# Will this change to a Trainium2 kernel pass its check?

The kernel runs 3 model parts in a row (tinyllama, hgrn, minicpm2) on the 8 cores of one Trainium2 chip. It is written with Tile and Bass and kept as a source tree under src/, which a build step joins into one file. The check builds it, runs it in the instruction-level simulator with the race detector on, and compares the outputs with a reference. The source before the change passes.

## The change

~~~diff
--- a/src/common/arena.py
+++ b/src/common/arena.py
@@ -3,6 +3,7 @@
 F32, BF16 = mybir.dt.float32, mybir.dt.bfloat16
 EPS = 1e-6
 RA, RB, RC, RD = (24576 * i for i in range(4))
+RAT, RBT, RDT = RA + 23040, RB + 23040, RD + 15360
 RXS, RX = 4, 6144
 RX0 = 4 * 24576
 TXR = RX0 + RXS * RX
@@ -12,28 +13,31 @@
 W0 = Y0 + 12288
 E0 = W0 + 16896
 C0 = E0 + 8448
-BYTES = C0 + 12928
+Z0 = C0 + 12928
+BYTES = Z0 + 1280
+HT, WT = H0 + 12288, W0 + 13824
 TABLE = {
     "rx": (RX0, [128, RXS, 3072], BF16),
     "txr": (TXR, [128, 4608], BF16),
     "t_qkv": (RA, [128, 16, 384], BF16),
-    "t_kv": (RD, [128, 2, 16, 64], BF16),
     "t_o": (RA + 12288, [128, 16, 256], BF16),
     "t_gate": (RB, [128, 16, 704], BF16),
     "t_up": (RC, [128, 16, 704], BF16),
+    "t_kv": (RD, [128, 2, 16, 64], BF16),
     "t_down": (RD, [128, 6, 2048], BF16),
-    "h_yuf": (RB, [128, 3, 12, 192], BF16),
-    "h_o": (RB + 13824, [96, 2, 1536], BF16),
-    "h_gate": (RC, [128, 12, 512], BF16),
-    "h_up": (RC + 12288, [128, 12, 512], BF16),
-    "h_down": (RD, [128, 4, 1536], BF16),
-    "m_kraw": (RA, [128, 5, 24, 64], BF16),
-    "m_qkv": (RA + 15360, [128, 12, 320], BF16),
-    "m_up": (RA, [128, 12, 480], BF16),
-    "m_v": (RB, [128, 5, 24, 64], BF16),
-    "m_o": (RB + 15360, [64, 3, 1536], BF16),
-    "m_gate": (RD + 12288, [128, 12, 480], BF16),
-    "m_down": (RC, [128, 4, 1536], BF16),
+    "h_yuf": (RA, [128, 3, 12, 192], BF16),
+    "h_o": (RA + 13824, [96, 2, 1536], BF16),
+    "h_gate": (H0, [128, 12, 512], BF16),
+    "h_up": (Y0, [128, 12, 512], BF16),
+    "h_down": (X0, [128, 4, 1536], BF16),
+    "m_kraw": (RB, [128, 24, 5, 64], BF16),
+    "m_qkv": (RB + 15360, [128, 12, 320], BF16),
+    "kT": (RC, [128, 12, 640], BF16),
+    "m_o": (RC + 15360, [64, 3, 1536], BF16),
+    "m_v": (RD, [128, 24, 5, 64], BF16),
+    "m_gate": (RA, [128, 12, 480], BF16),
+    "m_up": (RA + 11520, [128, 12, 480], BF16),
+    "m_down": (RB, [128, 4, 1536], BF16),
     "xt": (X0, [128, 3, 2048], BF16),
     "hT": (H0, [128, 16, 384], BF16),
     "junk": (Y0, [128, 2048], BF16),
@@ -52,7 +56,7 @@
     "tu": (W0 + 12288, [128, 2, 192], F32),
     "x1": (W0 + 13824, [128, 2, 384], F32),
     "rxa": (W0 + 3072, [128, 2304], BF16),
-    "hx": (Y0, [128, 2, 12, 192], BF16),
+    "hx": (RDT, [128, 2, 12, 192], BF16),
     "zf": (W0, [96, 2, 192], F32),
     "tf": (W0 + 1536, [96, 2, 192], F32),
     "keep": (W0 + 3072, [96, 2, 192], F32),
@@ -60,7 +64,7 @@
     "trail": (W0 + 6144, [96, 2, 2, 192], F32),
     "zy": (W0 + 9216, [96, 2, 192], F32),
     "ty": (W0 + 10752, [96, 2, 192], F32),
-    "ts": (Y0 + 9216, [96, 2, 2, 192], BF16),
+    "ts": (RAT, [96, 2, 2, 192], BF16),
     "raw2": (E0, [128, 2, 3, 96], BF16),
     "own2": (E0 + 1152, [128, 2, 3, 96], F32),
     "own2g": (E0 + 3456, [128, 2, 3, 96], F32),
@@ -93,36 +97,35 @@
     "rb": (C0 + 9824, [128, 2, 192], F32),
     "sq": (C0 + 11360, [128, 384], BF16),
     "diag": (C0 + 12128, [96, 2, 96], F32),
-    "xr": (X0, [128, 8, 72], F32),
-    "x3": (X0 + 2304, [128, 288], BF16),
-    "h3": (X0 + 2880, [128, 288], BF16),
-    "x4": (X0 + 3456, [128, 288], F32),
-    "qkv3": (X0 + 4608, [24, 5, 64], F32),
-    "new3": (X0 + 5888, [24, 5, 64], BF16),
-    "rope3": (X0 + 6528, [24, 4, 128], F32),
-    "qblk": (X0 + 8576, [128, 940], BF16),
-    "p3": (X0 + 10464, [72, 641], BF16),
-    "tg3": (Y0, [128, 96], F32),
-    "th3": (Y0 + 384, [128, 96], F32),
-    "tw3": (Y0 + 768, [128, 96], F32),
-    "tu3": (Y0 + 1152, [128, 96], F32),
-    "hid3": (Y0 + 1536, [128, 4, 24], BF16),
-    "tx3": (Y0 + 1728, [128, 2, 288], BF16),
-    "pT3": (Y0 + 2880, [128, 5, 72], BF16),
-    "pick": (Y0 + 3616, [24, 72], BF16),
-    "vexp": (Y0 + 3776, [72, 128], BF16),
-    "diag3": (Y0 + 4032, [72, 72], BF16),
-    "mixT": (Y0 + 4192, [64, 3, 24], BF16),
-    "knew": (Y0 + 4352, [128, 12], BF16),
-    "trig3": (Y0 + 4384, [24, 2, 32], BF16),
-    "top3": (Y0 + 4512, [72, 3], F32),
-    "r3": (Y0 + 4544, [24, 4], F32),
-    "diag24": (Y0 + 4576, [24, 24], F32),
-    "rb24": (Y0 + 4672, [128, 2, 24], F32),
-    "sq3": (Y0 + 4864, [128, 288], BF16),
-    "y2": (Y0 + 5440, [128, 288], BF16),
-    "rows2": (Y0 + 6016, [24, 1536], BF16),
-    "kT": (H0, [128, 12, 640], BF16),
+    "xr": (RDT, [128, 8, 72], F32),
+    "x3": (RDT + 2304, [128, 288], BF16),
+    "h3": (RDT + 2880, [128, 288], BF16),
+    "x4": (RDT + 3456, [128, 288], F32),
+    "qkv3": (RDT + 4608, [24, 5, 64], F32),
+    "rows2": (RDT + 4608, [24, 1536], BF16),
+    "new3": (RDT + 5888, [24, 5, 64], BF16),
+    "rope3": (RDT + 6560, [24, 4, 128], F32),
+    "qblk": (WT, [128, 940], BF16),
+    "pT3": (WT + 1888, [128, 5, 72], BF16),
+    "mixT": (WT + 2624, [64, 3, 24], BF16),
+    "pick": (WT + 2784, [24, 72], BF16),
+    "p3": (HT, [72, 641], BF16),
+    "tg3": (HT + 1312, [128, 96], F32),
+    "th3": (HT + 1696, [128, 96], F32),
+    "tw3": (HT + 2080, [128, 96], F32),
+    "tu3": (HT + 2464, [128, 96], F32),
+    "hid3": (HT + 2848, [128, 4, 24], BF16),
+    "tx3": (RBT, [128, 2, 288], BF16),
+    "vexp": (RBT + 1152, [72, 128], BF16),
+    "sq3": (Z0, [128, 288], BF16),
+    "y2": (Z0, [128, 288], BF16),
+    "diag3": (Z0 + 576, [72, 72], BF16),
+    "knew": (Z0 + 736, [128, 12], BF16),
+    "trig3": (Z0 + 768, [24, 2, 32], BF16),
+    "top3": (Z0 + 896, [72, 3], F32),
+    "r3": (Z0 + 928, [24, 4], F32),
+    "diag24": (Z0 + 960, [24, 24], F32),
+    "rb24": (Z0 + 1056, [128, 2, 24], F32),
 }
 def open_all(nc, base, psum):
     m = SimpleNamespace(ps=psum)
--- a/src/common/consts.py
+++ b/src/common/consts.py
@@ -32,15 +32,17 @@
     pool.wait_ge(k.s.vz, 3)
     for h in range(2):
         pool.tensor_tensor(out=m.parity[:, h : h + 1], in0=m.diag[0:8, h, 0:1], in1=m.diag[0:8, h, 1:2], op=ALU.add).then_inc(cst, 1)
-def vectors(k, nd):
+def first(k):
     nc, m, s = k.nc, k.m, k.s
-    nc.scalar.dma_start(out=m.g0[:], in_=k.ins["tinyllama_g_a"][:].rearrange("(p k) -> p k", p=128)).then_inc(s.vin, 16)
+    nc.scalar.dma_start(out=m.g0[:], in_=k.ins["tinyllama_g_a"][:].rearrange("(p k) -> p k", p=128)).then_inc(s.g0, 16)
     nc.scalar.wait_ge(s.vz, 1)
     for key, (row, rows) in VEC.items():
         v = k.ins[key]
         nc.scalar.dma_start(out=m.vraw[row : row + rows, 0 : v.shape[0] // rows], in_=v[:].rearrange("(r n) -> r n", r=rows)).then_inc(s.vin, 16)
-    nc.tensor.wait_ge(s.cst, READY)
-    nc.tensor.wait_ge(s.vin, 16 * (len(VEC) + 1))
+def vectors(k, nd):
+    nc, m, s = k.nc, k.m, k.s
+    nc.tensor.wait_ge(s.vin, 16 * len(VEC))
+    nc.tensor.wait_ge(s.eD, nd - 2)
     pt = bank(m, nd % 3, BF16)[:, 0:64]
     nc.tensor.transpose(pt, m.vraw[:], m.ident[0:64, 0:64]).then_inc(s.fD, 1)
     nc.vector.wait_ge(s.fD, nd + 1)
--- a/src/common/ffn.py
+++ b/src/common/ffn.py
@@ -11,11 +11,13 @@
     nc, m, s = k.nc, k.m, k.s
     tok = rb[0].shape[1]
     def step(q):
-        (*weights, n), (j, i) = pairs[q // 2], divmod(q, 2)
+        (*weights, n, loaded), (j, i) = pairs[q // 2], divmod(q, 2)
         u, w = u0 + j, (u0 + j) % 2
         def fill(t):
             for wait in ready if q == 0 else ():
                 nc.tensor.wait_ge(*wait)
+            if i == 0 and loaded:
+                nc.tensor.wait_ge(*loaded)
             nc.tensor.wait_ge(s.eD, t - 2)
             for b in range(nb):
                 op = nc.tensor.matmul(bank(m, t % 3)[0:n, 0:tok], weights[i](b), x(b), start=b == 0, stop=b == nb - 1)
--- a/src/common/sems.py
+++ b/src/common/sems.py
@@ -1,9 +1,9 @@
 from types import SimpleNamespace
 from src.common.arena import RXS
-LDS = 16
+LDS = 18
 NAMES = (
     *("fD", "eD", "fA", "eA"),
-    *("cst", "vz", "vin", "cred"),
+    *("cst", "vz", "vin", "g0", "cred"),
     *("trig", "own", "kv", "sq", "ms", "rstd", "rope", "mx", "rcp", "nm", "pv", "mixed"),
     *("pay", "sqd", "powd", "dgd", "th", "tw", "hid"),
     *("hx", "tf", "rec", "ts", "ownd"),
--- a/src/common/stream.py
+++ b/src/common/stream.py
@@ -1,4 +1,4 @@
-DMAS = (4, 4, 4, 4, 4, 5, 4, 4, 4, 4, 4, 4, 5, 4, 4, 4)
+DMAS = (4, 4, 4, 4, 4, 4, 4, 4, 4, 4, 4, 4, 4, 4, 4, 4, 4, 4)
 def fetch(k, n, parts, *after):
     sp = k.nc.sync
     assert len(parts) == DMAS[n]
--- a/src/hgrn/feed.py
+++ b/src/hgrn/feed.py
@@ -3,9 +3,9 @@
 def hidden(k, c, u, piece, rb):
     m, s = k.m, k.s
     rx = exchange.view(k, piece, 288)
-    pairs = [(*[lambda b, t=t, j=j: t[:, b, 128 * j : 128 * j + 128] for t in (m.h_gate, m.h_up)], 128) for j in range(STEPS)]
+    pairs = [(*[lambda b, t=t, j=j: t[:, b, 128 * j : 128 * j + 128] for t in (m.h_gate, m.h_up)], 128, None) for j in range(STEPS)]
     hid = lambda j: m.hid[:, j, 192 * c : 192 * c + 192]
-    ready = [exchange.arrived(k, piece), stream.loaded(k, 9)]
+    ready = [exchange.arrived(k, piece), stream.loaded(k, 8), stream.loaded(k, 9)]
     return ffn.hidden(k, u, pairs, lambda b: block(rx, b), NB, (m.rb[:, c], lambda: (s.eA, rb())), hid, ready)
 def down(k, c, nd, na, u, sent, turns=TURNS):
     m, s = k.m, k.s
@@ -18,7 +18,7 @@
     rx = exchange.view(k, piece, 288)
     x = lambda b: rx[:, 2 * (b // 3) + 1, 96 * (b % 3) + 72 : 96 * (b % 3) + 96]
     gate, up = (lambda b, j, t=t: t[:, b, 128 * j : 128 * j + 128] for t in (m.h_gate, m.h_up))
-    nd = ffn.thin(k, nd, 0, NB, x, gate, up, (m.rb[:, 1, 168:192], (s.eA, rb)), [exchange.arrived(k, piece), stream.loaded(k, 9)])
+    nd = ffn.thin(k, nd, 0, NB, x, gate, up, (m.rb[:, 1, 168:192], (s.eA, rb)), [exchange.arrived(k, piece), stream.loaded(k, 8), stream.loaded(k, 9)])
     weights = lambda i, b: m.h_down[:, i, 128 * b : 128 * b + 128]
     return ffn.thin_sums(k, nd, STEPS, lambda i: m.hid3[:, i, :], weights, m.tx3[:, 0], [(s.tn, 3), stream.loaded(k, 10)])
 
--- a/src/hgrn/gates.py
+++ b/src/hgrn/gates.py
@@ -8,9 +8,10 @@
     at = VEC["hgrn_b_f"][0]
     both = k.m.vec[0:96, at : at + 2]
     k.nc.vector.tensor_scalar(out=k.m.bias[:], in0=both, scalar1=0.5, scalar2=0.75, op0=ALU.mult, op1=ALU.add).then_inc(k.s.rec, 1)
-def gain(k, c, rx, arrived):
+def gain(k, c, rx, arrived, read):
     nc, m, s = k.nc, k.m, k.s
     nc.vector.wait_ge(*arrived)
+    nc.vector.wait_ge(s.fA, read)
     for b in range(NB):
         x = rx[:, b // 2, 192 * (b % 2) : 192 * (b % 2) + 192]
         nc.vector.tensor_scalar(out=m.hx[:, c, b, :], in0=x, scalar1=column(k, "hgrn_g_a", b), scalar2=None, op0=ALU.mult).then_inc(s.hx, 1)
@@ -23,7 +24,7 @@
     def fill(q, w):
         def write(t):
             if q == 0:
-                nc.tensor.wait_ge(*stream.loaded(k, 7))
+                nc.tensor.wait_ge(*stream.loaded(k, 6))
             nc.tensor.wait_ge(s.eD, t - 2)
             for i in range(2):
                 for b in range(NB):
--- a/src/hgrn/mix.py
+++ b/src/hgrn/mix.py
@@ -4,6 +4,6 @@
     m, s = k.m, k.s
     weights = lambda i, b: m.h_o[:, i, 128 * b : 128 * b + 128]
     parts = m.txr[:, 2304 * c : 2304 * c + 2304]
-    ready = [(s.ts, c + 1), stream.loaded(k, 8)]
+    ready = [(s.ts, c + 1), stream.loaded(k, 7)]
     return ffn.down(k, nd, na, TURNS, 2, lambda i: m.ts[:, c, i, :], weights, lambda p: unit_place(parts, p), ready, sent)
 
--- a/src/hgrn/plan.py
+++ b/src/hgrn/plan.py
@@ -5,17 +5,18 @@
     m, ins = k.m, k.ins
     w = [blocks(ins[f"hgrn_w_{x}"], 0, 12) for x in "yuf"]
     parts = [(m.h_yuf[:, 2], w[2]), (m.h_yuf[:, 1], w[1]), *halves(m.h_yuf[:, 0], ins["hgrn_w_y"], 12)]
-    stream.fetch(k, 7, parts, *after)
+    stream.fetch(k, 6, parts, *after)
 def o(k):
     w = k.ins["hgrn_w_o"]
-    stream.fetch(k, 8, [(k.m.h_o[:, i, 768 * h : 768 * h + 768], w[96 * i : 96 * i + 96, 768 * h : 768 * h + 768]) for i in range(2) for h in range(2)])
-def gate_up(k):
-    stream.fetch(k, 9, halves(k.m.h_gate, k.ins["hgrn_w_mgate"], 12) + halves(k.m.h_up, k.ins["hgrn_w_mup"], 12))
+    stream.fetch(k, 7, [(k.m.h_o[:, i, 768 * h : 768 * h + 768], w[96 * i : 96 * i + 96, 768 * h : 768 * h + 768]) for i in range(2) for h in range(2)])
+def gate_up(k, *after):
+    stream.fetch(k, 8, stream.quarters(k.m.h_gate, k.ins["hgrn_w_mgate"], 12), *after)
+    stream.fetch(k, 9, stream.quarters(k.m.h_up, k.ins["hgrn_w_mup"], 12))
 def down(k, *after):
     stream.fetch(k, 10, stream.quarters(k.m.h_down, k.ins["hgrn_w_mdown"], 4), *after)
 def own(k, c, rx, arrived):
-    sp = k.nc.sync
-    sp.wait_ge(*arrived)
-    src = rx.rearrange("p s (j t) -> p (s j) t", j=2)[:, bass.ds((k.pid // 2) * 3, 3), bass.ds((k.pid % 2) * 96, 96)]
-    sp.dma_start(out=k.m.raw2[:, c], in_=src).then_inc(k.s.raw[c], 16)
+    q, pid = k.nc.scalar, k.pid_act
+    q.wait_ge(*arrived)
+    src = rx.rearrange("p s (j t) -> p (s j) t", j=2)[:, bass.ds((pid // 2) * 3, 3), bass.ds((pid % 2) * 96, 96)]
+    q.dma_start(out=k.m.raw2[:, c], in_=src).then_inc(k.s.raw[c], 16)
 
--- a/src/main.py
+++ b/src/main.py
@@ -10,7 +10,7 @@
     return {**t_config.SHARDS, **h_config.SHARDS, **m_config.SHARDS}
 def tile_stack_tinyllama_hgrn_minicpm2_kernel(tc, ins, outs):
     nc = tc.nc
-    k = SimpleNamespace(nc=nc, tc=tc, ins=ins, pid=nc.sync.partition_id(), s=sems.open_all(tc))
+    k = SimpleNamespace(nc=nc, tc=tc, ins=ins, pid=nc.sync.partition_id(), pid_act=nc.scalar.partition_id(), s=sems.open_all(tc))
     y0d = [nc.dram_tensor(f"y0d{c}", [8, 96, 512], BF16) for c in range(2)]
     y1d = [nc.dram_tensor(f"y1d{c}", [8, 96, 384], BF16) for c in range(2)]
     base = (nc.sbuf_base + 31) // 32 * 32
--- a/src/minicpm2/attend.py
+++ b/src/minicpm2/attend.py
@@ -46,13 +46,14 @@
     nc.tensor.wait_ge(s.m3, 5)
     nc.tensor.wait_ge(s.eD, nd)
     nc.tensor.wait_ge(s.eA, expanded)
-    nc.tensor.wait_ge(*stream.loaded(k, 12))
+    nc.tensor.wait_ge(*stream.loaded(k, 13))
     nc.tensor.matmul(ps, m.vexp[:], m.diag3[:], start=True, stop=False, skip_group_check=True)
     for j in range(PAIRS):
         for i in range(BLK):
-            last = j == PAIRS - 1 and i == BLK - 1
-            w = m.m_v[:, i, 2 * j : 2 * j + 2, :].rearrange("p b e -> p (b e)")
-            op = nc.tensor.matmul(ps[:, 6 * j : 6 * j + 6], w, m.pT3[:, i, 6 * j : 6 * j + 6], start=False, stop=last, skip_group_check=True)
+            for half in range(2):
+                at = 6 * j + 3 * half
+                out = ps[64 * half : 64 * half + 64, at : at + 3]
+                op = nc.tensor.matmul(out, m.m_v[:, 2 * j + half, i, :], m.pT3[:, i, at : at + 3], start=False, stop=i == BLK - 1, skip_group_check=True)
     op.then_inc(s.fD, 1)
     view = ps.rearrange("p (j h g) -> p h g j", h=2, g=G)
     nc.vector.wait_ge(s.fD, nd + 1)
--- a/src/minicpm2/feed.py
+++ b/src/minicpm2/feed.py
@@ -6,17 +6,17 @@
 def output(k, nd, mixed):
     m, s = k.m, k.s
     weights = lambda i, b: m.m_o[:, i, 128 * b : 128 * b + 128]
-    return ffn.thin_sums(k, nd, G, lambda i: m.mixT[:, i, :], weights, m.tx3[:, 1], [(s.eD, mixed), stream.loaded(k, 13)])
+    return ffn.thin_sums(k, nd, G, lambda i: m.mixT[:, i, :], weights, m.tx3[:, 1], [(s.eD, mixed), stream.loaded(k, 14)])
 def hidden(k, nd, rb):
     nc, m, s = k.nc, k.m, k.s
     x = lambda b: m.h3[:, 24 * b : 24 * b + 24]
     gate, up = (lambda b, j, t=t: t[:, b, HIDDEN[j] : HIDDEN[j] + 128] for t in (m.m_gate, m.m_up))
-    ready = [(s.m3, 6), stream.loaded(k, 11), stream.loaded(k, 14)]
+    ready = [(s.m3, 6), stream.loaded(k, 15), stream.loaded(k, 16)]
     nd = ffn.thin(k, nd, 1, NB, x, gate, up, (m.rb24[:, 0], (s.eA, rb)), ready)
     nc.vector.wait_ge(s.tn, 6)
     nc.vector.memset(m.hid3[0:32, 3, :], 0.0).then_inc(s.m3, 1)
     weights = lambda i, b: m.m_down[:, i, 128 * b : 128 * b + 128]
-    return ffn.thin_sums(k, nd, 4, lambda i: m.hid3[:, i, :], weights, m.tx3[:, 0], [(s.m3, 8), stream.loaded(k, 15)], (s.sent3, 16))
+    return ffn.thin_sums(k, nd, 4, lambda i: m.hid3[:, i, :], weights, m.tx3[:, 0], [(s.m3, 8), stream.loaded(k, 17)], (s.sent3, 16))
 def close(k, nd):
     nc, m, s = k.nc, k.m, k.s
     v = nc.vector
--- a/src/minicpm2/keys.py
+++ b/src/minicpm2/keys.py
@@ -6,10 +6,11 @@
 def pair(k, j, na):
     nc, m, s = k.nc, k.m, k.s
     pt = bank(m, 3 + na % 3, BF16)[:, 0:640]
-    nc.tensor.wait_ge(*stream.loaded(k, 5))
+    nc.tensor.wait_ge(*stream.loaded(k, 11))
     nc.tensor.wait_ge(s.eA, na - 2)
     for i in range(BLK):
-        op = nc.tensor.transpose(pt[:, 128 * i : 128 * i + 128], m.m_kraw[:, i, 2 * j : 2 * j + 2, :].rearrange("p b e -> p (b e)"), m.ident[:])
+        for half in range(2):
+            op = nc.tensor.transpose(pt[64 * half : 64 * half + 64, 128 * i : 128 * i + 128], m.m_kraw[:, 2 * j + half, i, :], m.ident[:])
     op.then_inc(s.fA, 1)
     nc.scalar.wait_ge(s.fA, na + 1)
     nc.scalar.activation(out=m.kT[:, j, :], in_=pt, func=ACTF.Copy).then_inc(s.eA, 1)
--- a/src/minicpm2/plan.py
+++ b/src/minicpm2/plan.py
@@ -5,25 +5,25 @@
     for i, key in enumerate(("cos", "sin")):
         k.nc.sync.dma_start(out=k.m.trig3[:, i], in_=k.ins[f"minicpm2_{key}"][0:1, :].to_broadcast([24, 32])).then_inc(k.s.trig3, 16)
 def _past(tile, past):
-    rows = past[:, 0, :, :].rearrange("b (p k) e -> p k b e", k=BLK)
-    return [(tile[:, i], rows[:, i]) for i in range(BLK)]
+    rows = past[:, 0, :, :].rearrange("b (p k) e -> p b (k e)", k=BLK)
+    flat = tile[:].rearrange("p b k e -> p b (k e)")
+    return [(flat[:, 6 * i : 6 * i + 6], rows[:, 6 * i : 6 * i + 6]) for i in range(4)]
 def keys(k, *after):
-    stream.fetch(k, 5, _past(k.m.m_kraw, k.ins["minicpm2_k_past"]), *after)
+    stream.fetch(k, 11, _past(k.m.m_kraw, k.ins["minicpm2_k_past"]), *after)
 def qkv(k):
     m, ins = k.m, k.ins
     parts = halves(m.m_qkv[:, :, 0:192], ins["minicpm2_w_q"], 12)
     parts += [(m.m_qkv[:, :, at : at + 64], blocks(ins[f"minicpm2_{key}"], 0, 12)) for at, key in ((192, "w_k"), (256, "w_v"))]
-    stream.fetch(k, 6, parts)
-def gate(k):
-    stream.fetch(k, 11, quarters(k.m.m_gate, k.ins["minicpm2_w_gate"], 12))
+    stream.fetch(k, 12, parts)
 def values(k, *after):
-    stream.fetch(k, 12, _past(k.m.m_v, k.ins["minicpm2_v_past"]), *after)
+    stream.fetch(k, 13, _past(k.m.m_v, k.ins["minicpm2_v_past"]), *after)
 def o(k):
     w = k.ins["minicpm2_w_o"][:, :].rearrange("(g e) n -> e g n", g=3)
-    stream.fetch(k, 13, [(k.m.m_o[:, :, 384 * i : 384 * i + 384], w[:, :, 384 * i : 384 * i + 384]) for i in range(4)])
-def up(k, *after):
-    stream.fetch(k, 14, quarters(k.m.m_up, k.ins["minicpm2_w_up"], 12), *after)
+    stream.fetch(k, 14, [(k.m.m_o[:, :, 384 * i : 384 * i + 384], w[:, :, 384 * i : 384 * i + 384]) for i in range(4)])
+def gate_up(k, *after):
+    stream.fetch(k, 15, quarters(k.m.m_gate, k.ins["minicpm2_w_gate"], 12), *after)
+    stream.fetch(k, 16, quarters(k.m.m_up, k.ins["minicpm2_w_up"], 12))
 def down(k, *after):
     w = k.ins["minicpm2_w_down"]
-    stream.fetch(k, 15, [(k.m.m_down[:, i], w[at : at + 128, :]) for i, at in enumerate(HIDDEN)], *after)
+    stream.fetch(k, 17, [(k.m.m_down[:, i], w[at : at + 128, :]) for i, at in enumerate(HIDDEN)], *after)
 
--- a/src/minicpm2/project.py
+++ b/src/minicpm2/project.py
@@ -7,7 +7,7 @@
     nc, m, s = k.nc, k.m, k.s
     ps = bank(m, nd % 3)[0:24, 0:320]
     nc.tensor.wait_ge(s.m3, 1)
-    nc.tensor.wait_ge(*stream.loaded(k, 6))
+    nc.tensor.wait_ge(*stream.loaded(k, 12))
     nc.tensor.wait_ge(s.eD, nd - 2)
     for b in range(NB):
         op = nc.tensor.matmul(ps, m.h3[:, 24 * b : 24 * b + 24], m.m_qkv[:, b, :], start=b == 0, stop=b == NB - 1)
--- a/src/schedule.py
+++ b/src/schedule.py
@@ -22,10 +22,13 @@
     t_plan.qkv(k)
     t_plan.small(k)
     t_plan.o(k)
-    t_plan.gate_up(k)
-    e0 = consts.vectors(k, 0)
+    t_plan.gate_up(k, 0)
+    t_plan.gate_up(k, 1)
+    consts.first(k)
     embed.pack(k)
+    e0 = 0
     nd, na = embed.run(k, e0), 0
+    nd = consts.vectors(k, nd)
     seen, exped, turned = {}, {}, {}
     def step(u):
         nonlocal nd, na
@@ -48,7 +51,6 @@
             seen[t - 1] = nd
     nd = project.flip(k, 2, nd)
     seen[2] = nd
-    t_plan.down(k, (s.kv, 34), exchange.arrived(k, 1))
     for u in range(15):
         step(u)
         if u == 10:
@@ -90,8 +92,12 @@
         exchange.gather(k, 2 + c, m.txp[:, c], s.sent[c])
         exchange.let_go(k, c)
         sums(c, 192, 2, 1 + c, 0)()
-    m_plan.keys(k, (s.fD, nd))
-    m_plan.qkv(k)
+    t_plan.gate_up(k, 2, exchange.arrived(k, 3))
+    t_plan.down(k, (s.kv, 34))
+    h_plan.gates(k, (s.fD, nd))
+    h_plan.o(k)
+    h_plan.gate_up(k, exchange.arrived(k, 1))
+    h_plan.down(k)
     def key(j):
         def run():
             nonlocal na
@@ -113,18 +119,14 @@
         pool.wait_ge(s.eA, na)
         exchange.scatter(k, 4 + c, m.txr[:, 0:3072].rearrange("p (s f) -> p s f", s=8), s.sentr[0])
         exchange.let_go(k, 2 + c)
-    downed = na
-    for j in range(12):
-        key(j)()
-    turned = na
-    h_plan.gates(k, (s.fD, gated))
-    h_plan.o(k)
-    h_plan.gate_up(k)
-    h_plan.down(k, (s.fA, downed))
-    m_plan.gate(k)
+    fed = na
+    m_plan.keys(k, (s.fD, gated))
+    m_plan.qkv(k)
+    m_plan.values(k, (s.fA, na), exchange.arrived(k, 7))
+    m_plan.o(k)
     gates.biases(k)
     for c in range(2):
-        gates.gain(k, c, exchange.view(k, 6 + c, 384), exchange.arrived(k, 6 + c))
+        gates.gain(k, c, exchange.view(k, 6 + c, 384), exchange.arrived(k, 6 + c), fed)
         h_plan.own(k, c, exchange.view(k, 6 + c, 384), exchange.arrived(k, 6 + c))
         steps = gates.steps(k, c, rb(c))
         steps[1:1] = [root(c, 32, 6, 1536, 2 + c)]
@@ -136,7 +138,9 @@
         nd = pipeline.run(nd, steps)
         if c == 0:
             sums(1, 192, 2, 4, 16)()
-        merge.prepare(k, c)
+            for j in range(12):
+                key(j)()
+            turned = na
     for c in range(2):
         nd, na = h_mix.run(k, c, nd, na, (s.sentr[0], 32))
         pool.wait_ge(s.eD, nd)
@@ -146,13 +150,13 @@
         exchange.let_go(k, 6 + c)
     nd0, na0 = nd, na
     for c in range(2):
+        merge.prepare(k, c)
         nd = pipeline.run(nd, [merge.mixed(k, c, 8 + c, 48, summed, 2 + c)])
         sums(c, 96, 3, 5 + c, 32)()
     merge.residual(k, nd)
-    m_plan.values(k, (s.fA, na0), (s.eD, nd0))
-    m_plan.o(k)
     m_plan.small(k)
-    m_plan.up(k, (s.eA, turned))
+    m_plan.gate_up(k, (s.fA, na0), (s.eD, nd0), exchange.arrived(k, 11))
+    m_plan.down(k)
     enter.clear(k)
     steps = h_feed.hidden(k, 0, u, 10, rb(0))
     steps[2:2] = [root(0, 48, None, 1536, 4)]
@@ -173,7 +177,6 @@
     flipped, expanded = nd, na
     m_attend.scores(k, [(s.eD, flipped), (s.eA, turned)])
     nd = pipeline.run(nd, steps[4:], 0)
-    m_plan.down(k, (s.fD, nd))
     m_attend.softmax(k)
     nd = m_attend.turn(k, nd)
     nd = m_attend.mix(k, nd, expanded)
--- a/src/tinyllama/embed.py
+++ b/src/tinyllama/embed.py
@@ -1,5 +1,6 @@
 from concourse import mybir
 from src.common.arena import BF16, EPS, bank
+from src.common.consts import READY
 from src.tinyllama.config import D
 ALU, ACTF = mybir.AluOpType, mybir.ActivationFunctionType
 def pack(k):
@@ -9,6 +10,8 @@
         nc.gpsimd.tensor_copy(out=m.t_qkv[:, :, 256 + 64 * i : 320 + 64 * i], in_=m.t_kv[:, i]).then_inc(s.kv, 1)
 def run(k, nd):
     nc, m, s = k.nc, k.m, k.s
+    nc.tensor.wait_ge(s.cst, READY)
+    nc.vector.wait_ge(s.g0, 16)
     for t in range(3):
         nc.scalar.wait_ge(s.xin[t], 16)
         nc.scalar.wait_ge(s.sq, t)
--- a/src/tinyllama/feed.py
+++ b/src/tinyllama/feed.py
@@ -4,9 +4,12 @@
     m, s = k.m, k.s
     rx = exchange.view(k, piece, 384)
     x = lambda b: rx[:, b // 2, 192 * (b % 2) : 192 * (b % 2) + 192]
-    pairs = [(*[lambda b, t=t, at=at, n=n: t[:, b, at : at + n] for t in (m.t_gate, m.t_up)], n) for at, n in HIDDEN]
+    loads = {0: stream.loaded(k, 2), 2: stream.loaded(k, 3), 4: stream.loaded(k, 4)}
+    pairs = []
+    for j, (at, n) in enumerate(HIDDEN):
+        pairs.append((*[lambda b, t=t, at=at, n=n: t[:, b, at : at + n] for t in (m.t_gate, m.t_up)], n, loads.get(j)))
     hid = lambda j: m.hid[0 : HIDDEN[j][1], j, 192 * c : 192 * c + 192]
-    ready = [exchange.arrived(k, piece), stream.loaded(k, 2), stream.loaded(k, 3)]
+    ready = [exchange.arrived(k, piece)]
     return ffn.hidden(k, u, pairs, x, NB, (m.rb[:, c], lambda: (s.eA, rb())), hid, ready)
 def down(k, c, nd, na, u, sent):
     m, s = k.m, k.s
@@ -14,5 +17,5 @@
     weights = lambda i, b: m.t_down[0 : HIDDEN[i][1], i, 128 * b : 128 * b + 128]
     place = lambda pair: m.txr[:, 192 * pair[0] : 192 * pair[0] + 384].rearrange("p (j t) -> p j t", j=2)
     turns = [(2 * q, 2 * q + 1) for q in range(8)]
-    return ffn.down(k, nd, na, turns, len(HIDDEN), hid, weights, place, [(s.hid, u), stream.loaded(k, 4)], (s.sentr[0], sent))
+    return ffn.down(k, nd, na, turns, len(HIDDEN), hid, weights, place, [(s.hid, u), stream.loaded(k, 5)], (s.sentr[0], sent))
 
--- a/src/tinyllama/plan.py
+++ b/src/tinyllama/plan.py
@@ -18,12 +18,15 @@
     sp.dma_start(out=m.own[:], in_=own.rearrange("(t p) n -> p t n", p=96)).then_inc(k.s.own, 16)
 def o(k):
     stream.fetch(k, 1, stream.quarters(k.m.t_o, k.ins["tinyllama_w_o"], 16))
-def gate_up(k):
-    stream.fetch(k, 2, stream.quarters(k.m.t_gate, k.ins["tinyllama_w_gate"], 16))
-    stream.fetch(k, 3, stream.quarters(k.m.t_up, k.ins["tinyllama_w_up"], 16))
+def gate_up(k, i, *after):
+    cols = slice(256 * i, min(256 * i + 256, 704))
+    parts = []
+    for t, key in ((k.m.t_gate, "gate"), (k.m.t_up, "up")):
+        parts += stream.halves(t[:, :, cols], k.ins[f"tinyllama_w_{key}"][:, cols], 16)
+    stream.fetch(k, 2 + i, parts, *after)
 def down(k, *after):
     w, t = k.ins["tinyllama_w_down"], k.m.t_down
     parts = [(t[:, 2 * i : 2 * i + 2], blocks(w, 256 * i, 2)) for i in range(2)]
     parts += [(t[0:96, 4 + i], w[512 + 96 * i : 608 + 96 * i, :]) for i in range(2)]
-    stream.fetch(k, 4, parts, *after)
+    stream.fetch(k, 5, parts, *after)
 
~~~

## Review

The change moves many SBUF tiles in src/common/arena.py to new regions and reorders the weight loads in src/schedule.py. This read asks in which order src/schedule.py issues loads, compute steps and exchanges before the change.

~~~text
$ cat -n src/schedule.py | sed -n '1,80p'
1	from src.common import consts, exchange, norm, pipeline, rows
2	from src.hgrn import feed as h_feed
3	from src.hgrn import gates, merge
4	from src.hgrn import mix as h_mix
5	from src.hgrn import plan as h_plan
6	from src.minicpm2 import attend as m_attend
7	from src.minicpm2 import enter, keys
8	from src.minicpm2 import feed as m_feed
9	from src.minicpm2 import plan as m_plan
10	from src.minicpm2 import project as m_project
11	from src.tinyllama import attend, close, embed
12	from src.tinyllama import feed as t_feed
13	from src.tinyllama import mix as t_mix
14	from src.tinyllama import plan as t_plan
15	from src.tinyllama import project
16	ROWS0 = [192 * j + 96 * h for h in range(2) for j in range(2)]
17	ROWS1 = [96 * j for j in range(3)]
18	def attention(k):
19	    m, s, pool = k.m, k.s, k.nc.gpsimd
20	    consts.matrices(k)
21	    t_plan.x(k)
22	    t_plan.qkv(k)
23	    t_plan.small(k)
24	    t_plan.o(k)
25	    t_plan.gate_up(k)
26	    e0 = consts.vectors(k, 0)
27	    embed.pack(k)
28	    nd, na = embed.run(k, e0), 0
29	    seen, exped, turned = {}, {}, {}
30	    def step(u):
31	        nonlocal nd, na
32	        if u < 12:
33	            na = attend.scores(k, u, na, seen[u // 4], turned.get(u - 3))
34	            exped[u] = na
35	        if 1 <= u < 13:
36	            attend.weigh(k, u - 1, exped[u - 1])
37	        if 2 <= u < 14:
38	            on_d = u % 2 == 0
39	            attend.turn(k, u - 2, nd if on_d else na)
40	            nd, na = nd + on_d, na + (not on_d)
41	            turned[u - 2] = (s.eD, nd) if on_d else (s.eA, na)
42	        if u >= 3:
43	            attend.mix(k, u - 3, turned[u - 3], 2 if u >= 11 else 0)
44	    for t in range(3):
45	        na = project.qkv(k, t, na, e0 + 2 * t + 2)
46	        if t:
47	            nd = project.flip(k, t - 1, nd)
48	            seen[t - 1] = nd
49	    nd = project.flip(k, 2, nd)
50	    seen[2] = nd
51	    t_plan.down(k, (s.kv, 34), exchange.arrived(k, 1))
52	    for u in range(15):
53	        step(u)
54	        if u == 10:
55	            attend.collect(k, 8, 0, 192, 0, 0)
56	            attend.collect(k, 8, 192, 256, 1, 0)
57	            pool.wait_ge(s.mixed, 1)
58	            exchange.gather(k, 0, m.txp[:, 0], s.sent[0])
59	    attend.collect(k, 12, 256, 384, 1, 64)
60	    pool.wait_ge(s.mixed, 3)
61	    exchange.gather(k, 1, m.txp[:, 1], s.sent[1])
62	    return nd, na
63	def layers(k, y0d, y1d):
64	    m, s, pool = k.m, k.s, k.nc.gpsimd
65	    nd, na = attention(k)
66	    at, y0, y1 = {}, {}, {}
67	    def sums(c, n, blocks, sqd, sent):
68	        def run():
69	            nonlocal na
70	            na = norm.sums(k, c, na, n, blocks, (s.sqd, sqd), sent)
71	            at["summed"] = na
72	        return run
73	    def root(c, got, owners, d, r):
74	        def run():
75	            nonlocal na
76	            na = norm.root(k, c, na, got, owners, d, r)
77	        return run
78	    def spread(c, r):
79	        def run():
80	            nonlocal na
~~~

Lines 18 to 62 showed the attention stage: consts.matrices, then the first loads, consts.vectors before embed.run with e0, then t_plan.down behind s.kv 34 and exchange.arrived 1. This read asks how src/schedule.py orders the later stages, where the change moves keys, values, gates and downs.

~~~text
$ cat -n src/schedule.py | sed -n '80,159p'
80	            nonlocal na
81	            na = norm.spread(k, c, na, r)
82	            at["rb", c] = na
83	        return run
84	    summed = lambda: at["summed"]
85	    rb = lambda c: lambda: at["rb", c]
86	    at["summed"] = 0
87	    for c in range(2):
88	        nd = t_mix.run(k, c, nd, exchange.view(k, c, 384), exchange.arrived(k, c), 16, summed())
89	        pool.wait_ge(s.pay, 1 + c)
90	        exchange.gather(k, 2 + c, m.txp[:, c], s.sent[c])
91	        exchange.let_go(k, c)
92	        sums(c, 192, 2, 1 + c, 0)()
93	    m_plan.keys(k, (s.fD, nd))
94	    m_plan.qkv(k)
95	    def key(j):
96	        def run():
97	            nonlocal na
98	            na = keys.pair(k, j, na)
99	        return run
100	    u = 0
101	    for c in range(2):
102	        steps = t_feed.hidden(k, c, u, 2 + c, rb(c))
103	        steps[2:2] = [root(c, 16, 8, 2048, c)]
104	        steps[4:4] = [spread(c, c)]
105	        if c:
106	            steps[7:7] = [close.step(k, 0, 4, 32, summed, y0)]
107	            steps[11:11] = [sums(0, 192, 2, 3, 16), rows.step(k, 0, 512, ROWS0, lambda: (s.eD, y0[0]), 0, y0d[0], s.root0)]
108	        nd = pipeline.run(nd, steps)
109	        u += 6
110	        gated = nd
111	        nd, na = t_feed.down(k, c, nd, na, u, 16 * c)
112	        pool.wait_ge(s.eD, nd)
113	        pool.wait_ge(s.eA, na)
114	        exchange.scatter(k, 4 + c, m.txr[:, 0:3072].rearrange("p (s f) -> p s f", s=8), s.sentr[0])
115	        exchange.let_go(k, 2 + c)
116	    downed = na
117	    for j in range(12):
118	        key(j)()
119	    turned = na
120	    h_plan.gates(k, (s.fD, gated))
121	    h_plan.o(k)
122	    h_plan.gate_up(k)
123	    h_plan.down(k, (s.fA, downed))
124	    m_plan.gate(k)
125	    gates.biases(k)
126	    for c in range(2):
127	        gates.gain(k, c, exchange.view(k, 6 + c, 384), exchange.arrived(k, 6 + c))
128	        h_plan.own(k, c, exchange.view(k, 6 + c, 384), exchange.arrived(k, 6 + c))
129	        steps = gates.steps(k, c, rb(c))
130	        steps[1:1] = [root(c, 32, 6, 1536, 2 + c)]
131	        steps[3:3] = [spread(c, 2 + c)]
132	        if c == 0:
133	            steps[4:4] = [close.step(k, 1, 5, 32, summed, y0)]
134	        else:
135	            steps[5:5] = [rows.step(k, 1, 512, ROWS0, lambda: (s.eD, y0[1]), 0, y0d[1], s.root0)]
136	        nd = pipeline.run(nd, steps)
137	        if c == 0:
138	            sums(1, 192, 2, 4, 16)()
139	        merge.prepare(k, c)
140	    for c in range(2):
141	        nd, na = h_mix.run(k, c, nd, na, (s.sentr[0], 32))
142	        pool.wait_ge(s.eD, nd)
143	        pool.wait_ge(s.eA, na)
144	        pool.wait_ge(s.raw[c], 16)
145	        exchange.scatter(k, 8 + c, m.txr[:, 2304 * c : 2304 * c + 2304].rearrange("p (s f) -> p s f", s=8), s.sentr[c])
146	        exchange.let_go(k, 6 + c)
147	    nd0, na0 = nd, na
148	    for c in range(2):
149	        nd = pipeline.run(nd, [merge.mixed(k, c, 8 + c, 48, summed, 2 + c)])
150	        sums(c, 96, 3, 5 + c, 32)()
151	    merge.residual(k, nd)
152	    m_plan.values(k, (s.fA, na0), (s.eD, nd0))
153	    m_plan.o(k)
154	    m_plan.small(k)
155	    m_plan.up(k, (s.eA, turned))
156	    enter.clear(k)
157	    steps = h_feed.hidden(k, 0, u, 10, rb(0))
158	    steps[2:2] = [root(0, 48, None, 1536, 4)]
159	    steps[4:4] = [spread(0, 4)]
~~~

The schedule is issued in Python order, so the memory map decides which moved tiles overlap. This read asks where src/common/arena.py places each tile before the change.

~~~text
$ cat -n src/common/arena.py | sed -n '1,80p'
1	from types import SimpleNamespace
2	from concourse import mybir
3	F32, BF16 = mybir.dt.float32, mybir.dt.bfloat16
4	EPS = 1e-6
5	RA, RB, RC, RD = (24576 * i for i in range(4))
6	RXS, RX = 4, 6144
7	RX0 = 4 * 24576
8	TXR = RX0 + RXS * RX
9	X0 = TXR + 9216
10	H0 = X0 + 12288
11	Y0 = H0 + 15360
12	W0 = Y0 + 12288
13	E0 = W0 + 16896
14	C0 = E0 + 8448
15	BYTES = C0 + 12928
16	TABLE = {
17	    "rx": (RX0, [128, RXS, 3072], BF16),
18	    "txr": (TXR, [128, 4608], BF16),
19	    "t_qkv": (RA, [128, 16, 384], BF16),
20	    "t_kv": (RD, [128, 2, 16, 64], BF16),
21	    "t_o": (RA + 12288, [128, 16, 256], BF16),
22	    "t_gate": (RB, [128, 16, 704], BF16),
23	    "t_up": (RC, [128, 16, 704], BF16),
24	    "t_down": (RD, [128, 6, 2048], BF16),
25	    "h_yuf": (RB, [128, 3, 12, 192], BF16),
26	    "h_o": (RB + 13824, [96, 2, 1536], BF16),
27	    "h_gate": (RC, [128, 12, 512], BF16),
28	    "h_up": (RC + 12288, [128, 12, 512], BF16),
29	    "h_down": (RD, [128, 4, 1536], BF16),
30	    "m_kraw": (RA, [128, 5, 24, 64], BF16),
31	    "m_qkv": (RA + 15360, [128, 12, 320], BF16),
32	    "m_up": (RA, [128, 12, 480], BF16),
33	    "m_v": (RB, [128, 5, 24, 64], BF16),
34	    "m_o": (RB + 15360, [64, 3, 1536], BF16),
35	    "m_gate": (RD + 12288, [128, 12, 480], BF16),
36	    "m_down": (RC, [128, 4, 1536], BF16),
37	    "xt": (X0, [128, 3, 2048], BF16),
38	    "hT": (H0, [128, 16, 384], BF16),
39	    "junk": (Y0, [128, 2048], BF16),
40	    "qk": (Y0, [128, 3, 5, 64], F32),
41	    "turned": (Y0 + 3840, [128, 3, 5, 64], BF16),
42	    "v": (Y0 + 5760, [128, 3, 64], BF16),
43	    "qkT": (Y0 + 6144, [128, 3, 384], BF16),
44	    "e": (Y0 + 8448, [128, 3, 384], BF16),
45	    "rope": (W0, [128, 2, 4, 160], F32),
46	    "own": (W0 + 5120, [96, 4, 256], BF16),
47	    "pT": (W0 + 7168, [128, 3, 384], BF16),
48	    "hid": (W0, [128, 6, 384], BF16),
49	    "tg": (W0 + 7680, [128, 2, 192], F32),
50	    "th": (W0 + 9216, [128, 2, 192], F32),
51	    "tw": (W0 + 10752, [128, 2, 192], F32),
52	    "tu": (W0 + 12288, [128, 2, 192], F32),
53	    "x1": (W0 + 13824, [128, 2, 384], F32),
54	    "rxa": (W0 + 3072, [128, 2304], BF16),
55	    "hx": (Y0, [128, 2, 12, 192], BF16),
56	    "zf": (W0, [96, 2, 192], F32),
57	    "tf": (W0 + 1536, [96, 2, 192], F32),
58	    "keep": (W0 + 3072, [96, 2, 192], F32),
59	    "zu": (W0 + 4608, [96, 2, 192], F32),
60	    "trail": (W0 + 6144, [96, 2, 2, 192], F32),
61	    "zy": (W0 + 9216, [96, 2, 192], F32),
62	    "ty": (W0 + 10752, [96, 2, 192], F32),
63	    "ts": (Y0 + 9216, [96, 2, 2, 192], BF16),
64	    "raw2": (E0, [128, 2, 3, 96], BF16),
65	    "own2": (E0 + 1152, [128, 2, 3, 96], F32),
66	    "own2g": (E0 + 3456, [128, 2, 3, 96], F32),
67	    "x2": (E0 + 5760, [128, 2, 3, 96], F32),
68	    "xs": (E0 + 8064, [128, 3, 24], F32),
69	    "ident": (C0, [128, 128], BF16),
70	    "ones": (C0 + 256, [128, 128], BF16),
71	    "causal": (C0 + 512, [128, 128], BF16),
72	    "identf": (C0 + 768, [128, 128], F32),
73	    "onesf": (C0 + 1280, [128, 128], F32),
74	    "half": (C0 + 1792, [128, 1], F32),
75	    "eps": (C0 + 1824, [128, 1], F32),
76	    "parity": (C0 + 1856, [8, 2], F32),
77	    "vraw": (C0 + 1888, [64, 128], BF16),
78	    "vec": (C0 + 2144, [128, 64], F32),
79	    "g0": (C0 + 2400, [128, 16], BF16),
80	    "trig": (C0 + 2432, [128, 2, 3, 32], BF16),
~~~

Lines 1 to 80 gave the old offsets as far as trig. Hazards: consts order lost for embed; overlays in RA to RD, HT and WT; hx after the arrival and fA; own on the scalar queue; partition-64 outputs. Which engines does embed.run put ahead of the constants?

~~~text
$ cat -n src/tinyllama/embed.py | sed -n '1,50p'
1	from concourse import mybir
2	from src.common.arena import BF16, EPS, bank
3	from src.tinyllama.config import D
4	ALU, ACTF = mybir.AluOpType, mybir.ActivationFunctionType
5	def pack(k):
6	    nc, m, s = k.nc, k.m, k.s
7	    nc.gpsimd.wait_ge(s.kv, 32)
8	    for i in range(2):
9	        nc.gpsimd.tensor_copy(out=m.t_qkv[:, :, 256 + 64 * i : 320 + 64 * i], in_=m.t_kv[:, i]).then_inc(s.kv, 1)
10	def run(k, nd):
11	    nc, m, s = k.nc, k.m, k.s
12	    for t in range(3):
13	        nc.scalar.wait_ge(s.xin[t], 16)
14	        nc.scalar.wait_ge(s.sq, t)
15	        nc.scalar.activation(out=m.junk[:], in_=m.xt[:, t, :], func=ACTF.Square, accum_out=m.ss[:, t : t + 1]).then_inc(s.sq, 1)
16	        x = m.xt[:, t, :].rearrange("q (p b) -> q b p", b=16)
17	        for half in range(2):
18	            n = nd + 2 * t + half
19	            pt = bank(m, n % 3, BF16).rearrange("p (b t) -> p b t", b=8)
20	            nc.tensor.wait_ge(s.xin[t], 16)
21	            if n >= 3:
22	                nc.tensor.wait_ge(s.eD, n - 2)
23	            for i in range(8):
24	                op = nc.tensor.transpose(pt[:, i, :], x[:, 8 * half + i, :], m.ident[:])
25	            op.then_inc(s.fD, 1)
26	            nc.vector.wait_ge(s.fD, n + 1)
27	            gain = m.g0[:, 8 * half : 8 * half + 8].unsqueeze(2).to_broadcast([128, 8, 128])
28	            out = m.hT[:, 8 * half : 8 * half + 8, t * 128 : t * 128 + 128]
29	            nc.vector.tensor_tensor(out=out, in0=pt, in1=gain, op=ALU.mult).then_inc(s.eD, 1)
30	    nc.vector.wait_ge(s.sq, 3)
31	    nc.vector.tensor_scalar(out=m.ss[:, 0:3], in0=m.ss[:, 0:3], scalar1=1.0 / D, scalar2=EPS, op0=ALU.mult, op1=ALU.add).then_inc(s.ms, 1)
32	    nc.gpsimd.wait_ge(s.ms, 1)
33	    nc.gpsimd.tensor_tensor(out=m.rs[:, 0:3], in0=m.ss[:, 0:3], in1=m.half[:].to_broadcast([128, 3]), op=ALU.pow).then_inc(s.rstd, 1)
34	    nc.gpsimd.wait_ge(s.rstd, 1)
35	    nc.gpsimd.tensor_scalar(out=m.rs[:, 3:6], in0=m.rs[:, 0:3], scalar1=0.125, scalar2=None, op0=ALU.mult).then_inc(s.rstd, 1)
36	    return nd + 6
~~~

embed.run line 26 lets the vector engine wait on fD before its first gain, and its transposes will follow the added wait on s.cst; the pool makes the powers. This read asks who increments s.cst, s.vz and s.vin in src/common/consts.py and which matrices READY covers.

~~~text
$ cat -n src/common/consts.py | sed -n '1,55p'
1	from concourse import mybir
2	from src.common.arena import BF16, EPS, bank
3	ALU = mybir.AluOpType
4	NEG = -1e30
5	READY = 10
6	VEC = {
7	    "tinyllama_g_m": (0, 2),
8	    "hgrn_g_a": (2, 12),
9	    "hgrn_b_u": (14, 2),
10	    "hgrn_b_f": (16, 2),
11	    "hgrn_b_o": (18, 3),
12	    "hgrn_g_m": (21, 3),
13	    "minicpm2_g_a": (24, 12),
14	    "minicpm2_g_m": (36, 12),
15	}
16	def column(k, key, j, rows=128):
17	    at = VEC[key][0] + j
18	    return k.m.vec[0:rows, at : at + 1]
19	def matrices(k):
20	    m, pool, cst = k.m, k.nc.gpsimd, k.s.cst
21	    pool.memset(m.vraw[:], 0.0).then_inc(k.s.vz, 1)
22	    zero = m.rb[:, 0, 0:128]
23	    for out, value in ((m.ones[:], 1.0), (zero, 0.0), (m.onesf[:], 1.0), (m.half[:], -0.5), (m.eps[:], EPS)):
24	        pool.memset(out, value).then_inc(cst, 1)
25	    pool.wait_ge(cst, 5)
26	    for out, in_, op, fill in ((m.ident, m.ones[:], ALU.is_equal, 0.0), (m.causal, zero, ALU.is_ge, NEG), (m.identf, m.onesf[:], ALU.is_equal, 0.0)):
27	        pool.affine_select(out=out[:], in_=in_, pattern=[[-1, 128]], compare_op=op, fill=fill, base=0, channel_multiplier=1).then_inc(cst, 1)
28	    pool.wait_ge(cst, 8)
29	    for h in range(2):
30	        a = m.identf[0:8, h:8:2]
31	        pool.tensor_tensor(out=m.diag[0:8, h, 0:2], in0=a[:, 0:2], in1=a[:, 2:4], op=ALU.add).then_inc(k.s.vz, 1)
32	    pool.wait_ge(k.s.vz, 3)
33	    for h in range(2):
34	        pool.tensor_tensor(out=m.parity[:, h : h + 1], in0=m.diag[0:8, h, 0:1], in1=m.diag[0:8, h, 1:2], op=ALU.add).then_inc(cst, 1)
35	def vectors(k, nd):
36	    nc, m, s = k.nc, k.m, k.s
37	    nc.scalar.dma_start(out=m.g0[:], in_=k.ins["tinyllama_g_a"][:].rearrange("(p k) -> p k", p=128)).then_inc(s.vin, 16)
38	    nc.scalar.wait_ge(s.vz, 1)
39	    for key, (row, rows) in VEC.items():
40	        v = k.ins[key]
41	        nc.scalar.dma_start(out=m.vraw[row : row + rows, 0 : v.shape[0] // rows], in_=v[:].rearrange("(r n) -> r n", r=rows)).then_inc(s.vin, 16)
42	    nc.tensor.wait_ge(s.cst, READY)
43	    nc.tensor.wait_ge(s.vin, 16 * (len(VEC) + 1))
44	    pt = bank(m, nd % 3, BF16)[:, 0:64]
45	    nc.tensor.transpose(pt, m.vraw[:], m.ident[0:64, 0:64]).then_inc(s.fD, 1)
46	    nc.vector.wait_ge(s.fD, nd + 1)
47	    nc.vector.tensor_copy(out=m.vec[:], in_=pt).then_inc(s.eD, 1)
48	    return nd + 1
~~~

Lines 24 to 34 give s.cst its 5, 3 and 2 increments against READY 10, so the tensor wait added in embed keeps the constants in order. This read asks which engines fill and empty the banks in src/common/ffn.py, in particular whether the last t_down turn signals fA or fD.

~~~text
$ cat -n src/common/ffn.py | sed -n '1,80p'
1	from concourse import mybir
2	from src.common.arena import bank
3	ALU, ACTF = mybir.AluOpType, mybir.ActivationFunctionType
4	def _gate(k, u, n, tok, hid):
5	    nc, m, s, w = k.nc, k.m, k.s, u % 2
6	    nc.vector.wait_ge(s.th, u + 1)
7	    nc.vector.scalar_tensor_tensor(out=m.tw[0:n, w, 0:tok], in0=m.th[0:n, w, 0:tok], scalar=1.0, in1=m.tg[0:n, w, 0:tok], op0=ALU.add, op1=ALU.mult).then_inc(s.tw, 1)
8	    nc.vector.wait_ge(s.tw, u + 1)
9	    nc.vector.scalar_tensor_tensor(out=hid, in0=m.tw[0:n, w, 0:tok], scalar=0.5, in1=m.tu[0:n, w, 0:tok], op0=ALU.mult, op1=ALU.mult).then_inc(s.hid, 1)
10	def hidden(k, u0, pairs, x, nb, rb, hid, ready):
11	    nc, m, s = k.nc, k.m, k.s
12	    tok = rb[0].shape[1]
13	    def step(q):
14	        (*weights, n), (j, i) = pairs[q // 2], divmod(q, 2)
15	        u, w = u0 + j, (u0 + j) % 2
16	        def fill(t):
17	            for wait in ready if q == 0 else ():
18	                nc.tensor.wait_ge(*wait)
19	            nc.tensor.wait_ge(s.eD, t - 2)
20	            for b in range(nb):
21	                op = nc.tensor.matmul(bank(m, t % 3)[0:n, 0:tok], weights[i](b), x(b), start=b == 0, stop=b == nb - 1)
22	            op.then_inc(s.fD, 1)
23	        def drain(t):
24	            nc.vector.wait_ge(s.fD, t + 1)
25	            if q == 0:
26	                nc.vector.wait_ge(*rb[1]())
27	            if i and u >= 2:
28	                nc.vector.wait_ge(s.hid, u - 1)
29	            nc.vector.tensor_tensor(out=(m.tg, m.tu)[i][0:n, w, 0:tok], in0=bank(m, t % 3)[0:n, 0:tok], in1=rb[0][0:n], op=ALU.mult).then_inc(s.eD, 1)
30	            if i == 0:
31	                nc.scalar.wait_ge(s.eD, t + 1)
32	                if u >= 2:
33	                    nc.scalar.wait_ge(s.tw, u - 1)
34	                nc.scalar.activation(out=m.th[0:n, w, 0:tok], in_=m.tg[0:n, w, 0:tok], func=ACTF.Tanh, scale=0.5).then_inc(s.th, 1)
35	            elif j:
36	                _gate(k, u - 1, pairs[j - 1][2], tok, hid(j - 1))
37	            if q == 2 * len(pairs) - 1:
38	                nc.vector.wait_ge(s.eD, t + 1)
39	                _gate(k, u, n, tok, hid(j))
40	        return fill, drain
41	    return [step(q) for q in range(2 * len(pairs))]
42	def down(k, nd, na, pairs, steps, hid, weights, out, ready, sent, between=lambda q: None):
43	    nc, m, s = k.nc, k.m, k.s
44	    for w in ready:
45	        nc.tensor.wait_ge(*w)
46	    for q, pair in enumerate(pairs):
47	        on_d = q % 2 == 0
48	        t = (nd if on_d else na) + q // 2
49	        ps = bank(m, t % 3 + (0 if on_d else 3))[:, 0:384].rearrange("p (j t) -> p j t", j=2)
50	        nc.tensor.wait_ge(s.eD if on_d else s.eA, t - 2)
51	        for j, block in enumerate(pair):
52	            for i in range(steps):
53	                op = nc.tensor.matmul(ps[:, j, :], weights(i, block), hid(i), start=i == 0, stop=i == steps - 1, skip_group_check=True)
54	        op.then_inc(s.fD if on_d else s.fA, 1)
55	        between(q)
56	        place = out(pair)
57	        if len(place.shape) == 4:
58	            ps = ps.rearrange("p j (h t) -> p j h t", h=2)
59	        if on_d:
60	            nc.vector.wait_ge(s.fD, t + 1)
61	            if q == 0:
62	                nc.vector.wait_ge(*sent)
63	            nc.vector.tensor_copy(out=place, in_=ps).then_inc(s.eD, 1)
64	        else:
65	            nc.scalar.wait_ge(s.fA, t + 1)
66	            if q == 1:
67	                nc.scalar.wait_ge(*sent)
68	            nc.scalar.activation(out=place, in_=ps, func=ACTF.Copy).then_inc(s.eA, 1)
69	    return nd + (len(pairs) + 1) // 2, na + len(pairs) // 2
70	def thin(k, nd, r, nb, x, gate, up, rb, ready):
71	    nc, m, s = k.nc, k.m, k.s
72	    ps = bank(m, nd % 3)[:, 0:192].rearrange("p (i m t) -> p i m t", i=2, m=4)
73	    nc.tensor.wait_ge(s.eD, nd - 2)
74	    for w in ready:
75	        nc.tensor.wait_ge(*w)
76	    for i, weights in enumerate((gate, up)):
77	        for j in range(4):
78	            for b in range(nb):
79	                op = nc.tensor.matmul(ps[:, i, j, :], weights(b, j), x(b), start=b == 0, stop=b == nb - 1, skip_group_check=True)
80	    op.then_inc(s.fD, 1)
~~~

Line 47 alternates banks and tinyllama's eight turns end on an odd turn, so the last t_down matmul signals fA and fed covers hx over t_down; index 2 of a pair at line 36 stays n. This read asks how src/hgrn/merge.py uses own2, rx slots and s.ownd, since merge.prepare moves behind h_mix.

~~~text
$ cat -n src/hgrn/merge.py | sed -n '1,80p'
1	from concourse import mybir
2	from src.common import exchange, fold
3	from src.common.consts import column
4	ALU, ACTF = mybir.AluOpType, mybir.ActivationFunctionType
5	def prepare(k, c):
6	    v, m, s = k.nc.vector, k.m, k.s
7	    v.wait_ge(s.raw[c], 16)
8	    for j in range(3):
9	        op = v.tensor_scalar(out=m.own2[:, c, j], in0=m.raw2[:, c, j], scalar1=column(k, "hgrn_b_o", j), scalar2=None, op0=ALU.add)
10	    op.then_inc(s.ownd, 1)
11	    v.wait_ge(s.ownd, 2 * c + 1)
12	    for j in range(3):
13	        op = v.tensor_scalar(out=m.own2g[:, c, j], in0=m.own2[:, c, j], scalar1=column(k, "hgrn_g_m", j), scalar2=None, op0=ALU.mult)
14	    op.then_inc(s.ownd, 1)
15	def mixed(k, c, piece, sent, summed, pay):
16	    nc, m, s = k.nc, k.m, k.s
17	    fill = lambda t: fold.fill(k, t, exchange.view(k, piece, 288), exchange.arrived(k, piece))
18	    def drain(t):
19	        ps = fold.total(m, t, 288).rearrange("p (j t) -> p j t", j=3)
20	        nc.vector.wait_ge(s.fD, t + 1)
21	        nc.vector.wait_ge(s.ownd, 2 * c + 2)
22	        nc.vector.wait_ge(s.sent[c], sent)
23	        for j in range(3):
24	            out = m.txp[:, c, 96 * j : 96 * j + 96]
25	            op = nc.vector.scalar_tensor_tensor(out=out, in0=ps[:, j], scalar=column(k, "hgrn_g_m", j), in1=m.own2g[:, c, j], op0=ALU.mult, op1=ALU.add)
26	        op.then_inc(s.pay, 1)
27	        nc.vector.tensor_tensor(out=m.x2[:, c], in0=ps, in1=m.own2[:, c], op=ALU.add).then_inc(s.eD, 1)
28	        nc.scalar.wait_ge(s.eD, t + 1)
29	        nc.scalar.wait_ge(s.fA, summed())
30	        nc.scalar.activation(out=m.sq[:, 0:288].rearrange("p (j t) -> p j t", j=3), in_=m.x2[:, c], func=ACTF.Square).then_inc(s.sqd, 1)
31	        nc.gpsimd.wait_ge(s.pay, pay + 1)
32	        exchange.gather(k, piece + 2, m.txp[:, c, 0:288], s.sent[c])
33	        exchange.let_go(k, piece)
34	    return fill, drain
35	def closed(k, c, piece, sent, mark):
36	    nc, m, s = k.nc, k.m, k.s
37	    def fill(t):
38	        mark[c] = t + 1
39	        fold.fill(k, t, exchange.view(k, piece, 288), exchange.arrived(k, piece))
40	    def drain(t):
41	        nc.vector.wait_ge(s.fD, t + 1)
42	        nc.vector.wait_ge(s.sent[c], sent)
43	        v = lambda x: x.rearrange("p (j t) -> p j t", j=3)
44	        nc.vector.tensor_tensor(out=v(m.txp[:, c, 0:288]), in0=v(fold.total(m, t, 288)), in1=m.x2[:, c], op=ALU.add).then_inc(s.eD, 1)
45	    return fill, drain
46	def residual(k, nd):
47	    nc, m, s = k.nc, k.m, k.s
48	    nc.scalar.wait_ge(s.eD, nd)
49	    nc.scalar.activation(out=m.xs[:], in_=m.x2[:, 1, :, 72:96], func=ACTF.Copy).then_inc(s.sqd, 1)
50	    nc.gpsimd.wait_ge(s.sqd, 7)
51	    xs = m.xs[:].rearrange("p j t -> p (j t)")
52	    nc.gpsimd.remote_dma_broadcast_einops(m.xr[:], xs, s.xr, s.sentx, repeat="R p f -> S p R f")
~~~

The one semaphore that prepare and mixed share is s.ownd, with the vector's own counts 2c+1 and 2c+2, and own2 and own2g pass from one to the other on the vector, so the later position of prepare keeps the counts valid. residual at line 52 writes xr on every core after piece 9, which each core sends behind its h_mix. This read asks what src/minicpm2/enter.py clears, on which engine and behind which wait.

~~~text
$ cat -n src/minicpm2/enter.py | sed -n '1,60p'
1	from concourse import mybir
2	from src.common import exchange, fold
3	from src.common.arena import bank
4	from src.common.consts import VEC
5	from src.minicpm2.config import D, DEPTH, NB
6	ALU, ACTF = mybir.AluOpType, mybir.ActivationFunctionType
7	def clear(k):
8	    k.nc.gpsimd.memset(k.m.qblk[:], 0.0).then_inc(k.s.p3, 1)
9	    one = k.m.ident[0:24, 0:24].unsqueeze(2).to_broadcast([24, 24, 3])
10	    k.nc.gpsimd.tensor_copy(out=k.m.pick[:].rearrange("p (a g) -> p a g", g=3), in_=one).then_inc(k.s.p3, 1)
11	def run(k, nd, na, r):
12	    nc, m, s = k.nc, k.m, k.s
13	    v = nc.vector
14	    piece = 12 + r
15	    fold.fill(k, nd, exchange.view(k, piece, 288), exchange.arrived(k, piece))
16	    ps = fold.total(m, nd, 288)
17	    v.wait_ge(s.fD, nd + 1)
18	    if r == 0:
19	        v.wait_ge(s.xr, 16)
20	        x = m.x3
21	        own = m.xr[:].rearrange("p (a h) f -> p h a f", h=2)[:, 1]
22	        four = lambda y: y.rearrange("p (a f) -> p a f", a=4)
23	        v.tensor_tensor(out=four(x[:]), in0=four(ps), in1=own, op=ALU.add).then_inc(s.eD, 1)
24	    else:
25	        x = m.x4
26	        v.scalar_tensor_tensor(out=x[:], in0=ps, scalar=DEPTH, in1=m.x3[:], op0=ALU.mult, op1=ALU.add).then_inc(s.eD, 1)
27	    nc.scalar.wait_ge(s.eD, nd + 1)
28	    nc.scalar.activation(out=m.sq3[:], in_=x[:], func=ACTF.Square).then_inc(s.a3, 1)
29	    v.wait_ge(s.eD, nd + 1)
30	    at = VEC["minicpm2_g_m" if r else "minicpm2_g_a"][0]
31	    gain = m.vec[:, at : at + NB].unsqueeze(2).to_broadcast([128, NB, 24])
32	    blocks = lambda y: y[:].rearrange("p (b t) -> p b t", b=NB)
33	    v.tensor_tensor(out=blocks(m.h3), in0=blocks(x), in1=gain, op=ALU.mult).then_inc(s.m3, 1)
34	    ss = bank(m, 3 + na % 3)[0:24, 0:1]
35	    nc.tensor.wait_ge(s.a3, 1 + 3 * r)
36	    nc.tensor.wait_ge(s.eA, na - 2)
37	    for b in range(NB):
38	        op = nc.tensor.matmul(ss, m.sq3[:, 24 * b : 24 * b + 24], m.ones[:, 0:1], start=b == 0, stop=b == NB - 1)
39	    op.then_inc(s.fA, 1)
40	    nc.scalar.wait_ge(s.fA, na + 1)
41	    nc.scalar.activation(out=m.r3[:, 0:1], in_=ss, func=ACTF.Identity, scale=1.0 / D, bias=m.eps[0:24]).then_inc(s.eA, 1)
42	    nc.gpsimd.wait_ge(s.eA, na + 1)
43	    nc.gpsimd.tensor_tensor(out=m.r3[:, 1:2], in0=m.r3[:, 0:1], in1=m.half[0:24], op=ALU.pow).then_inc(s.p3, 1)
44	    if r == 0:
45	        nc.gpsimd.wait_ge(s.p3, 3)
46	        nc.gpsimd.tensor_scalar(out=m.r3[:, 2:3], in0=m.r3[:, 1:2], scalar1=0.125, scalar2=None, op0=ALU.mult).then_inc(s.p3, 1)
47	        return nd + 1, na + 1
48	    v.wait_ge(s.p3, 5)
49	    v.tensor_scalar(out=m.diag24[:], in0=m.identf[0:24, 0:24], scalar1=m.r3[:, 1:2], scalar2=None, op0=ALU.mult).then_inc(s.m3, 1)
50	    na += 1
51	    ps = bank(m, 3 + na % 3)[:, 0:24]
52	    nc.tensor.wait_ge(s.m3, 7)
53	    nc.tensor.wait_ge(s.eA, na - 2)
54	    nc.tensor.matmul(ps, m.onesf[0:24, :], m.diag24[:], start=True, stop=True).then_inc(s.fA, 1)
55	    nc.scalar.wait_ge(s.fA, na + 1)
56	    nc.scalar.activation(out=m.rb24[:, 0], in_=ps, func=ACTF.Copy).then_inc(s.eA, 1)
57	    return nd + 1, na + 1
~~~

clear runs on the pool, behind the residual wait on s.sqd 7, and zeroes qblk, which the change lays over x1. This read asks how scores, softmax, turn and mix use kT, qblk, p3 and pT3 and PSUM.

~~~text
$ cat -n src/minicpm2/attend.py | sed -n '1,70p'
1	from concourse import mybir
2	from src.common import stream
3	from src.common.arena import BF16, bank
4	from src.minicpm2.config import BLK, G, PAIRS, PAST, ROWS
5	ALU, ACTF, AX = mybir.AluOpType, mybir.ActivationFunctionType, mybir.AxisListType
6	def scores(k, ready):
7	    nc, m, s = k.nc, k.m, k.s
8	    ps = m.ps[0:ROWS, 6 * 512 : 6 * 512 + PAST + 1]
9	    for w in ready:
10	        nc.tensor.wait_ge(*w)
11	    for j in range(PAIRS):
12	        nc.tensor.matmul(ps[:, 0:512], m.qblk[:, 72 * j : 72 * j + 72], m.kT[:, j, 0:512], start=j == 0, stop=j == PAIRS - 1)
13	    for j in range(PAIRS):
14	        q = m.qblk[:, 72 * j : 72 * j + 72]
15	        nc.tensor.matmul(ps[:, 512:PAST], q, m.kT[:, j, 512:], start=j == 0, stop=False, skip_group_check=True)
16	        op = nc.tensor.matmul(ps[:, PAST : PAST + 1], q, m.knew[:, j : j + 1], start=False, stop=j == PAIRS - 1, skip_group_check=True)
17	    op.then_inc(s.sc, 1)
18	def softmax(k):
19	    nc, m, s = k.nc, k.m, k.s
20	    v = nc.vector
21	    ps = m.ps[0:ROWS, 6 * 512 : 6 * 512 + PAST + 1]
22	    v.wait_ge(s.sc, 1)
23	    v.tensor_reduce(out=m.top3[:, 0:1], in_=ps, axis=AX.X, op=ALU.max, negate=True).then_inc(s.m3, 1)
24	    nc.scalar.wait_ge(s.m3, 2)
25	    nc.scalar.activation(out=m.p3[:], in_=ps, func=ACTF.Exp, bias=m.top3[:, 0:1], accum_out=m.top3[:, 1:2]).then_inc(s.a3, 1)
26	    v.wait_ge(s.a3, 3)
27	    v.reciprocal(out=m.top3[:, 2:3], in_=m.top3[:, 1:2]).then_inc(s.m3, 1)
28	    v.wait_ge(s.m3, 3)
29	    v.tensor_scalar(out=m.p3[:], in0=m.p3[:], scalar1=m.top3[:, 2:3], scalar2=None, op0=ALU.mult).then_inc(s.m3, 1)
30	    v.wait_ge(s.m3, 4)
31	    v.tensor_scalar(out=m.diag3[:], in0=m.ident[0:ROWS, 0:ROWS], scalar1=m.p3[:, PAST : PAST + 1], scalar2=None, op0=ALU.mult).then_inc(s.m3, 1)
32	def turn(k, nd):
33	    nc, m, s = k.nc, k.m, k.s
34	    pt = bank(m, nd % 3, BF16)[:, 0 : BLK * ROWS].rearrange("p (k r) -> p k r", k=BLK)
35	    nc.tensor.wait_ge(s.m3, 4)
36	    nc.tensor.wait_ge(s.eD, nd - 2)
37	    for i in range(BLK):
38	        op = nc.tensor.transpose(pt[:, i, :], m.p3[:, 128 * i : 128 * i + 128], m.ident[0:ROWS, 0:ROWS])
39	    op.then_inc(s.fD, 1)
40	    nc.vector.wait_ge(s.fD, nd + 1)
41	    nc.vector.tensor_copy(out=m.pT3[:], in_=pt).then_inc(s.eD, 1)
42	    return nd + 1
43	def mix(k, nd, expanded):
44	    nc, m, s = k.nc, k.m, k.s
45	    ps = bank(m, nd % 3)[:, 0:ROWS]
46	    nc.tensor.wait_ge(s.m3, 5)
47	    nc.tensor.wait_ge(s.eD, nd)
48	    nc.tensor.wait_ge(s.eA, expanded)
49	    nc.tensor.wait_ge(*stream.loaded(k, 12))
50	    nc.tensor.matmul(ps, m.vexp[:], m.diag3[:], start=True, stop=False, skip_group_check=True)
51	    for j in range(PAIRS):
52	        for i in range(BLK):
53	            last = j == PAIRS - 1 and i == BLK - 1
54	            w = m.m_v[:, i, 2 * j : 2 * j + 2, :].rearrange("p b e -> p (b e)")
55	            op = nc.tensor.matmul(ps[:, 6 * j : 6 * j + 6], w, m.pT3[:, i, 6 * j : 6 * j + 6], start=False, stop=last, skip_group_check=True)
56	    op.then_inc(s.fD, 1)
57	    view = ps.rearrange("p (j h g) -> p h g j", h=2, g=G)
58	    nc.vector.wait_ge(s.fD, nd + 1)
59	    for half in range(2):
60	        op = nc.vector.tensor_copy(out=m.mixT[:, :, half::2], in_=view[64 * half : 64 * half + 64, half])
61	    op.then_inc(s.eD, 1)
62	    return nd + 1
~~~

mix at line 50 opens all 72 columns with start and one stop at line 53; the change gives each half column its own stop before further start=False products in that bank. This grep asks which docs lines state what start and stop do to a bank and where an output may begin on partition 64.

~~~text
$ grep -rnE 'pending|zero region|skip_group_check|stop=True.*(bank|region|clos|noth|sim)|tile_position|start=True.*(bank|zero|flag)' docs
(library or docs, not printed)
~~~

Line 431 of 01-tensor-engine derives the column of the array tile from the partition where the output starts and the row from that of the operands; line 113 of 02-psum gives stop no observable effect on hardware, while the simulator uses it to close a group. The split products keep skip_group_check=True. This read asks whether src/tinyllama/mix.py signals all its matmuls on fD, so that the fD wait of the gates load covers the reads of t_qkv, t_o, hT and the Y0 tiles.

~~~text
$ cat -n src/tinyllama/mix.py | sed -n '1,45p'
1	from concourse import mybir
2	from src.common import stream
3	from src.common.arena import bank
4	from src.common.consts import column
5	from src.tinyllama.config import NB
6	ALU, ACTF = mybir.AluOpType, mybir.ActivationFunctionType
7	def run(k, c, nd, rx, arrived, sent, summed):
8	    nc, m, s = k.nc, k.m, k.s
9	    ps = bank(m, nd % 3)[:, 0:384].rearrange("p (j t) -> p j t", j=2)
10	    nc.tensor.wait_ge(s.eD, nd - 2)
11	    nc.tensor.wait_ge(s.own, 16)
12	    nc.tensor.wait_ge(*stream.loaded(k, 1))
13	    nc.tensor.wait_ge(*arrived)
14	    for j in range(2):
15	        at = slice(128 * j, 128 * j + 128)
16	        for h in range(2):
17	            nc.tensor.matmul(ps[:, j, 96 * h : 96 * h + 96], m.own[:, 2 * c + h, at], m.ident[0:96, 0:96], start=h == 0, stop=False, skip_group_check=True)
18	        for b in range(NB):
19	            op = nc.tensor.matmul(ps[:, j, :], m.t_o[:, b, at], rx[:, b // 2, 192 * (b % 2) : 192 * (b % 2) + 192], start=False, stop=b == NB - 1, skip_group_check=True)
20	    op.then_inc(s.fD, 1)
21	    nc.vector.wait_ge(s.fD, nd + 1)
22	    nc.vector.wait_ge(s.sent[c], sent)
23	    for j in range(2):
24	        op = nc.vector.tensor_scalar(out=m.txp[:, c, 192 * j : 192 * j + 192], in0=ps[:, j, :], scalar1=column(k, "tinyllama_g_m", j), scalar2=None, op0=ALU.mult)
25	    op.then_inc(s.pay, 1)
26	    nc.scalar.wait_ge(s.pay, 1 + c)
27	    nc.scalar.wait_ge(s.fA, summed)
28	    nc.scalar.activation(out=m.sq[:].rearrange("p (j t) -> p j t", j=2), in_=ps, func=ACTF.Square).then_inc(s.sqd, 1)
29	    nc.vector.wait_ge(s.sqd, 1 + c)
30	    nc.vector.tensor_copy(out=m.x1[:, :, 192 * c : 192 * c + 192], in_=ps).then_inc(s.eD, 1)
31	    return nd + 1
~~~

mix.py line 20 signals fD, so the waits before h_yuf, h_gate, h_up and h_down cover the old tenants. x1 is written at mix.py 30. This read asks how src/tinyllama/close.py reads x1 and what it signals, since qblk, pT3, mixT and pick now lie on x1.

~~~text
$ cat -n src/tinyllama/close.py | sed -n '1,40p'
1	from concourse import mybir
2	from src.common import exchange, fold
3	ALU, ACTF = mybir.AluOpType, mybir.ActivationFunctionType
4	def step(k, c, piece, sent, summed, mark):
5	    nc, m, s = k.nc, k.m, k.s
6	    def fill(t):
7	        mark[c] = t + 1
8	        fold.fill(k, t, exchange.view(k, piece, 384), exchange.arrived(k, piece))
9	    def drain(t):
10	        nc.vector.wait_ge(s.fD, t + 1)
11	        nc.vector.wait_ge(s.sent[c], sent)
12	        v = lambda x: x.rearrange("p (j t) -> p j t", j=2)
13	        x1 = m.x1[:, :, 192 * c : 192 * c + 192]
14	        nc.vector.tensor_tensor(out=v(m.txp[:, c]), in0=v(fold.total(m, t, 384)), in1=x1, op=ALU.add).then_inc(s.eD, 1)
15	        nc.scalar.wait_ge(s.eD, t + 1)
16	        nc.scalar.wait_ge(s.fA, summed())
17	        nc.scalar.activation(out=m.sq[:], in_=m.txp[:, c], func=ACTF.Square).then_inc(s.sqd, 1)
18	        nc.gpsimd.wait_ge(s.eD, t + 1)
19	        exchange.gather(k, piece + 2, m.txp[:, c], s.sent[c])
20	        exchange.let_go(k, piece)
21	    return fill, drain
~~~

close.py line 14 reads x1 on the vector through the view of line 13, line 17 raises s.sqd, and enter.clear follows the pool's s.sqd 7 wait. Two points rest on no line that was read: the semaphore limit and a scalar-queue DMA at a dynamic offset. Does the changed kernel pass its check?

## Verdict

1. The change moves tiles, renumbers and reorders loads, delays vectors and merge.prepare, splits t_gate/t_up loads and puts raw2 on the scalar queue.
2. Constants: embed's tensor wait on cst 10 precedes its transposes; its vector gains follow fD (line 26). vectors uses n=6 and waits eD 4, when bank 0 is drained.
3. Overlays: gates waits fD after t_mix, covering t_qkv, t_o, hT, Y0 and xt. m_kraw waits gated. Eight t_down turns end on fA (ffn.py 47), so fed covers hx and m_v. m_gate and m_down wait na0/nd0.
4. xr lies on hx: residual follows piece 9 from every core, each behind its h_mix. qblk on x1: close.py 13-17 precedes sqd 7, then clear.
5. Queues: sync waits for piece 7 before close.step(1) is issued, but h_yuf, h_o and keys are ahead of it on sync, and close.step uses no sync. Scalar waits for piece 6, sent earlier.
6. Split mix: start clears the bank's has_written bits, not its data, on the quadrants that the product writes (02-psum), and the first product writes all 72 columns on 128 partitions; on hardware stop has no observable effect, and the simulator uses it to close a group (02-psum 113), but these products skip the group check. Output offset picks the array column (01-tensor-engine 431).
7. Open, weighed small: three more semaphores, and the dynamic scalar DMA. The heaviest risk, step 5, comes out ordered.

Forecast: passes.

## The check

~~~text
tile_stack_tinyllama_hgrn_minicpm2.py: 35 modules, 1507 lines
Relative error of output 0 in the simulator: 4.099e-03
Relative error of output 1 in the simulator: 5.728e-03
Relative error of output 2 in the simulator: 5.610e-03
1 passed
~~~

## What the pass rests on

The changed kernel passed with errors 4.099e-03, 5.728e-03 and 5.610e-03, so the answer passes holds. hx now shares RD with t_down and gain has a new wait on s.fA. How does the changed src/hgrn/gates.py place that wait before the writes of hx?

~~~text
$ cat -n src/hgrn/gates.py | sed -n '7,20p'
7	def biases(k):
8	    at = VEC["hgrn_b_f"][0]
9	    both = k.m.vec[0:96, at : at + 2]
10	    k.nc.vector.tensor_scalar(out=k.m.bias[:], in0=both, scalar1=0.5, scalar2=0.75, op0=ALU.mult, op1=ALU.add).then_inc(k.s.rec, 1)
11	def gain(k, c, rx, arrived, read):
12	    nc, m, s = k.nc, k.m, k.s
13	    nc.vector.wait_ge(*arrived)
14	    nc.vector.wait_ge(s.fA, read)
15	    for b in range(NB):
16	        x = rx[:, b // 2, 192 * (b % 2) : 192 * (b % 2) + 192]
17	        nc.vector.tensor_scalar(out=m.hx[:, c, b, :], in0=x, scalar1=column(k, "hgrn_g_a", b), scalar2=None, op0=ALU.mult).then_inc(s.hx, 1)
18	def steps(k, c, rb):
19	    nc, m, s = k.nc, k.m, k.s
20	    v, r = nc.vector, 1 + 4 * c
~~~

This grep asks whether lib or its stubs say that the race detector works from semaphore order or from overlap in simulated time.

~~~text
$ grep -rnE 'RaceCondition|race.?detect|vector clock|happens.before' lib/concourse
(library or docs, not printed)
~~~

gates.py lines 13 and 14 place the arrival wait and the fA wait directly before the twelve hx writes; lines 41 and 42 of race_detector.pyi declare RaceCondition and its subclass SemaphoreRace and do not say how order is judged. With line 14 removed, does the check report that hx overtakes the last odd t_down turn?

The wait on s.fA for fed guards t_down, whose last bytes at RD+15360 onward now also hold hx. ffn.down's turn 7 is on the fA side, so the vector has waited for turn 6 on fD only. Turn 7 reads columns 1792 to 2047 of each block; for block 3 these are bytes 12288+3584 to 12288+4096 of RD, inside hx of c 0. Piece 6 was sent before scatter 5, so its arrival orders nothing here. Without the wait, a data race on hx against t_down is expected.

~~~diff
--- a/src/hgrn/gates.py
+++ b/src/hgrn/gates.py
@@ -11,7 +11,6 @@
 def gain(k, c, rx, arrived, read):
     nc, m, s = k.nc, k.m, k.s
     nc.vector.wait_ge(*arrived)
-    nc.vector.wait_ge(s.fA, read)
     for b in range(NB):
         x = rx[:, b // 2, 192 * (b % 2) : 192 * (b % 2) + 192]
         nc.vector.tensor_scalar(out=m.hx[:, c, b, :], in0=x, scalar1=column(k, "hgrn_g_a", b), scalar2=None, op0=ALU.mult).then_inc(s.hx, 1)
~~~

Data race: the race detector likely raises RaceCondition between the vector's writes of hx for c 0 and the tensor engine's reads of t_down in turn 7 of the second tinyllama down product.

~~~text
tile_stack_tinyllama_hgrn_minicpm2.py: 35 modules, 1506 lines
E   concourse.bass_interp.WorkerRaceCondition: Worker process crashed during simulation: 1 (exit code 1), 2 (exit code 1), 3 (exit code 1), 4 (exit code 1), 7 (exit code 1)
E   Worker 1 raised bass_rust.RaceCondition: Single-core race (core 0)
E   WRITE(timed_kernel/hx_137) without proper synchronization with prior op READ(timed_kernel/t_down_105) which is PE instruction #847, but this WRITE is only synchronized with PE instructions through #843.
E   Prior Instruction I-1792 :  PE Matmult out=[dt.float32@banks_set+2560:[[4096, 128], [1, 192]]] in=[dt.bfloat16@timed_kernel/hid_130_set+1344:[[2304, 128], [1, 192]], dt.bfloat16@timed_kernel/t_down_105_set+7936:[[12288, 128], [1, 128]]] start_tensor_calc=False stop_tensor_calc=False tile_size=(128, 128) tile_position=(0, 0)  layer=timed_kernel
E   Current Instruction I-1830 : DVE TensorScalarPtr out=[dt.bfloat16@timed_kernel/hx_137_set+192:[[4608, 128], [1, 192]]] in=[dt.bfloat16@timed_kernel/rx_98_set+6336:[[12288, 128], [1, 192]], dt.float32@timed_kernel/vec_160_set+3:[[64, 128], [1, 1]]] op0=AluOpType.mult reverse0=False op1=AluOpType.bypass reverse1=False apply_transpose=False is_tensor_scalar_addr=False is_scalar_tensor_tensor=False is_tensor_tensor_scan=False negate_second_output=False  update:S[hx]++1 layer=timed_kernel
E   Prior READ AP: PhysicalAccessPattern(ap=[[12288, 128], [1, 128]], offset=7936, dtype=dt.bfloat16, dynamic_ap_info=None, memref='timed_kernel/t_down_105', memsetref='timed_kernel/t_down_105_set', shape_register=None, bass_ap=None)
E   Current WRITE AP: PhysicalAccessPattern(ap=[[4608, 128], [1, 192]], offset=192, dtype=dt.bfloat16, dynamic_ap_info=None, memref='timed_kernel/hx_137', memsetref='timed_kernel/hx_137_set', shape_register=None, bass_ap=None)
E   Shadow view of prior READ:933
E   Shadow view of current WRITE:1017
E   Prior Instruction Traceback:
E     File "test_sim_stack_tinyllama_hgrn_minicpm2.py", line 1161, in test_tile_stack_tinyllama_hgrn_minicpm2
E       _rtest()
E     File "test_sim_stack_tinyllama_hgrn_minicpm2.py", line 867, in test_tile_stack_tinyllama_hgrn_minicpm2
E       _ret = tile_stack_tinyllama_hgrn_minicpm2_kernel(tc, ins, outs)
E     File "src/main.py:20, in tile_stack_tinyllama_hgrn_minicpm2_kernel
E       schedule__layers(k, [x[:, :, :] for x in y0d], [x[:, :, :] for x in y1d])
E     File "src/schedule.py:117, in schedule__layers
E       nd, na = tinyllama_feed__down(k, c, nd, na, u, 16 * c)
E     File "src/tinyllama/feed.py:20, in tinyllama_feed__down
E       return common_ffn__down(k, nd, na, turns, len(tinyllama_config__HIDDEN), hid, weights, place, [(s.hid, u), common_stream__loaded(k, 5)], (s.sentr[0], sent))
E     File "src/common/ffn.py:55, in common_ffn__down
E       op = nc.tensor.matmul(ps[:, j, :], weights(i, block), hid(i), start=i == 0, stop=i == steps - 1, skip_group_check=True)
E   Current Instruction Traceback:
E     File "test_sim_stack_tinyllama_hgrn_minicpm2.py", line 1161, in test_tile_stack_tinyllama_hgrn_minicpm2
E       _rtest()
E     File "test_sim_stack_tinyllama_hgrn_minicpm2.py", line 867, in test_tile_stack_tinyllama_hgrn_minicpm2
E       _ret = tile_stack_tinyllama_hgrn_minicpm2_kernel(tc, ins, outs)
E     File "src/main.py:20, in tile_stack_tinyllama_hgrn_minicpm2_kernel
E       schedule__layers(k, [x[:, :, :] for x in y0d], [x[:, :, :] for x in y1d])
E     File "src/schedule.py:129, in schedule__layers
E       hgrn_gates__gain(k, c, common_exchange__view(k, 6 + c, 384), common_exchange__arrived(k, 6 + c), fed)
E     File "src/hgrn/gates.py:16, in hgrn_gates__gain
E       nc.vector.tensor_scalar(out=m.hx[:, c, b, :], in0=x, scalar1=common_consts__column(k, "hgrn_g_a", b), scalar2=None, op0=hgrn_gates__ALU.mult).then_inc(s.hx, 1)
E   caused by RuntimeError: in instruction I-1830: OpDebugInfo(OpDebugInfoData { op_name: None, tensorizer_id: None, filename: Some("tile_stack_tinyllama_hgrn_minicpm2.py"), lineno: Some(505), bass_funcname: Some("hgrn_gates__gain"), kernel_name: Some("test_tile_stack_tinyllama_hgrn_minicpm2:timed_kernel"), 
E   (The other workers' errors are in this exception's `raised`, and on stderr.)
1 failed
~~~

## Why

The change lays hx at RD + 15360, over the last bytes of t_down, and gives gain in src/hgrn/gates.py a wait on s.fA for fed before the vector engine writes hx. In src/common/ffn.py the even turns, counted from 0, signal s.fD, on which the vector waits; turn 7, the last of tinyllama's eight, signals s.fA. With the wait the check passed; with only that line removed, RaceCondition named the write of hx against a PE read of t_down at element 7936, in turn 7. The runs isolate this wait alone; the other overlays and moved loads passed together, untested singly. Here hx over t_down passed with the wait for the last turn and raced without it; before the change hx lay at Y0, apart from t_down, and passed without it.

Read before the verdict: src/schedule.py:1-80, src/schedule.py:80-159, src/common/arena.py:1-80, src/tinyllama/embed.py:1-50, src/common/consts.py:1-55, src/common/ffn.py:1-80, src/hgrn/merge.py:1-80, src/minicpm2/enter.py:1-60, src/minicpm2/attend.py:1-70, src/tinyllama/mix.py:1-45, src/tinyllama/close.py:1-40.
